# Will this change to a Trainium2 kernel pass its check?

The kernel runs 3 model parts in a row (gemma1b, dsv2, olmo1) on the 8 cores of one Trainium2 chip. It is written with Tile and Bass and kept as a source tree under src/, which a build step joins into one file. The check builds it, runs it in the instruction-level simulator with the race detector on, and compares the outputs with a reference. The source before the change passes.

## The change

~~~diff
--- a/src/gemma1b/out.py
+++ b/src/gemma1b/out.py
@@ -75,7 +75,8 @@
 def _send(k, g, scale, ready):
     k.dve.wait(k.m["x1 gained", g], ready)
     a = tt(k.dve, k.sb[f"h_src{g}"][:], norm_room(k, g)[1], over_tiles(scale, KT), ALU.mult)
-    k.m["hT", g] = k.exchange.gather(k.sb[f"hT{g}"][:], k.sb[f"h_src{g}"][:], "R p k t -> S p R k t", after=[a])
+    before = [k.m["hT", 0]] if g == 1 else []
+    k.m["hT", g] = k.exchange.gather(k.sb[f"hT{g}"][:], k.sb[f"h_src{g}"][:], "R p k t -> S p R k t", after=[a, *before])
     return a
 def second_end(k, g, bank):
     scale = k.sb["n_scale"][:, own(g)]
--- a/src/gemma1b/turn_x.py
+++ b/src/gemma1b/turn_x.py
@@ -1,7 +1,6 @@
 import concourse.bass as bass
 from src.common.kit import ACT, ALU, F32
-from src.common.norms import over_tokens
-from src.common.ops import activate, copy, mm, rsqrt, ts, tt, turn
+from src.common.ops import activate, copy, mm, rsqrt, ts, turn
 from src.gemma1b.config import EPS, KT, OWN
 SHARE = (0, 2, 4, 6, 8)
 TURN = (0, 7, 6)
@@ -22,9 +21,10 @@
     k.pe.wait(k.m["x"][2], k.banks.free[bank])
     for kt in tiles_:
         t = turn(k, k.banks.turn(bank, 128, 128, 128 * (kt - 4 * n)), k.sb["x_tok"][:, 2, bass.ds(kt, 128, step=KT)], k.c["ident"], mark=kt == tiles_[-1])
-    k.dve.wait(t)
-    src = k.banks.turn(bank, 128, 128 * len(tiles_)).rearrange("p (k t) -> p k t", k=len(tiles_))
-    e = tt(k.dve, k.sb["xT"][:, 4 * n : tiles_[-1] + 1, 256:384], src, over_tokens(k.g["g_a"][:, 4 * n : tiles_[-1] + 1], 128), ALU.mult)
+    k.act.wait(t, k.m["g_a"])
+    for kt in tiles_:
+        src, gain = k.banks.turn(bank, 128, 128, 128 * (kt - 4 * n)), k.g["g_a"][:, kt : kt + 1]
+        e = activate(k, k.sb["xT"][:, kt, 256:384], src, ACT.Copy, scale=gain)
     k.banks.free[bank] = e
     k.m.setdefault("xT rest", []).append(e)
 def pick(k):
--- a/src/phases/attention.py
+++ b/src/phases/attention.py
@@ -13,9 +13,9 @@
     inputs.load_tables(k)
     act_tables.use(k, "exp")
     consts.fill(k)
-    inputs.load_own(k)
     inputs.pad(k)
     consts.load_gains(k)
+    inputs.load_own(k)
     consts.load_rotation(k)
     d_inputs.load_small(k)
     consts.load_tables(k)
@@ -29,7 +29,7 @@
     inputs.load_x48(k)
     for k0 in (0, 3, 6):
         inputs.load_up(k, "w_up", 0, k0, k0 + 3)
-    inputs.load_up(k, "w_gate", 1, 0, 5)
+    inputs.load_up(k, "w_gate", 1, 0, 9)
 def turn_and_project_keys(k):
     warm(k, 8, 5)
     consts.first_gain(k)
@@ -50,15 +50,16 @@
         qkv.keys(k, kt)
 def first_queries(k):
     turn_x.token_ew(k, 0, 2)
+    turn_x.own_ew(k, 0, 7)
+    warm(k, 4, 5)
     qkv.scales(k, "k", 0)
     qkv.rotate(k, "k", 0, 0)
-    qkv.project(k, "q", 0)
-    turn_x.own_ew(k, 0, 7)
     qkv.scales(k, "k", 1)
     qkv.rotate(k, "k", 1, 1)
+    qkv.project(k, "q", 0)
+    qkv.scales(k, "q", 0)
+    tables.build_queries(k, 1, 0)
     qkv.turn_rotated(k, "k", 0, 0)
-    tables.build_queries(k, 1, 0)
-    qkv.scales(k, "q", 0)
     qkv.turn_rotated(k, "k", 1, 1)
     qkv.rotate(k, "q", 0, 0)
     turn_x.token_squares(k, 2)
@@ -67,51 +68,48 @@
     qkv.project(k, "v", 0)
     qkv.turn_rotated(k, "q", 0, 0)
     qkv.values(k, 0)
+    turn_x.turn_rest(k, 1, 4)
     attend.scores(k, 0, 2)
+    attend.softmax(k, 0, 2)
     qkv.project(k, "v", 1)
-    turn_x.turn_rest(k, 1, 6)
-    turn_x.turn_rest(k, 2, 4)
+    turn_x.turn_rest(k, 2, 6)
     qkv.values(k, 1)
-    attend.softmax(k, 0, 2)
     turn_x.token_ew(k, 2, 3)
     qkv.project(k, "k", 2)
     attend.turn_probs(k, 0, 5)
     qkv.scales(k, "k", 2)
     attend.mix(k, 0, 7)
-    qkv.rotate(k, "k", 2, 1)
+    qkv.project(k, "q", 1)
     out.partial(k, 0, ((0, 0, 3, False), (2, 3, 2, True), (3, 5, 2, False), (5, 7, 2, True)))
 def second_queries(k):
+    qkv.rotate(k, "k", 2, 1)
     turn_x.own_ew(k, 1, 7)
-    qkv.project(k, "q", 1)
     tables.build_queries(k, 1, 1)
-    qkv.turn_rotated(k, "k", 2, 1)
     qkv.scales(k, "q", 1)
     qkv.rotate(k, "q", 1, 0)
+    qkv.project(k, "v", 2)
+    qkv.turn_rotated(k, "k", 2, 1)
+    qkv.values(k, 2)
     consts.turn_gains(k, 5)
-    turn_x.own_x(k, 0)
-    qkv.project(k, "v", 2)
-    qkv.turn_rotated(k, "q", 1, 0)
-    attend.scores(k, 1, 3)
-    qkv.values(k, 2)
-    attend.softmax(k, 1, 3)
+    turn_x.own_x(k, 2)
 def residual(k):
     out.over_heads(k, 0, 0)
-    out.first_norm(k, 0, 6)
+    out.first_norm(k, 0, 3)
     out.second_start(k, 0)
-    attend.turn_probs(k, 1, 4)
+    qkv.turn_rotated(k, "q", 1, 0)
     out.second_squares(k, 0)
     out.second_start(k, 1)
     out.second_end(k, 0, 7)
-    attend.mix(k, 1, 5)
     out.second_squares(k, 1)
-    out.second_end(k, 1, 6)
-    out.partial(k, 1, ((2, 0, 5, False), (3, 5, 4, True)))
+    attend.scores(k, 1, 3)
+    out.second_end(k, 1, 5)
+    attend.softmax(k, 1, 3)
 def gemma1b_attention(k):
     first_loads(k)
     turn_and_project_keys(k)
     first_queries(k)
-    inputs.load_up(k, "w_gate", 1, 5, 9, k.m["w parts", 0].ready)
-    inputs.load_up(k, "w_up", 1, 0, 9)
+    inputs.load_up(k, "w_up", 1, 0, 9, k.m["w parts", 0].ready)
+    d_inputs.load_kv(k)
     second_queries(k)
     residual(k)
     act_tables.use(k, "gelu")
--- a/src/phases/mlp.py
+++ b/src/phases/mlp.py
@@ -1,13 +1,12 @@
 from src.common import act_tables
 from src.dsv2 import fold
 from src.dsv2 import inputs as d_inputs
-from src.gemma1b import finish, inputs, mlp, out
+from src.gemma1b import attend, finish, inputs, mlp, out
 UP = ((0, 2), (1, 3))
 def stream_for_dsv2(k):
-    d_inputs.load_kv(k, [k.m["hT", 0], k.m["kr", "q", 1], k.m["xo"]])
-    inputs.load_down(k, 0, 3)
+    inputs.load_down(k, 0, 3, k.m["hT", 1].ready)
     inputs.load_down(k, 3, 7)
-    d_inputs.load_tiles(k, "w_q", 0, 16)
+    d_inputs.load_tiles(k, "w_q", 0, 16, [k.m["head scale", "q", 1], k.m["xo"]])
     d_inputs.load_tiles(k, "w_lift", 0, 4)
     d_inputs.load_tiles(k, "w_o", 0, 16)
 def gemma1b_down(k, g, banks=(0, 1, 2)):
@@ -15,11 +14,13 @@
         mlp.down_part(k, g, c, banks[c], c == 1)
 def last_group(k, n):
     return {
-        1: [lambda: fold.turn_tables(k, 7)],
-        4: [lambda: out.late_residual(k, 0, 4, 5)],
-        6: [lambda: out.late_residual(k, 1, 4, 5)],
-        7: [lambda: out.late_residual(k, 2, 4, 5)],
-        8: [lambda: out.late_residual(k, 3, 4, 5)],
+        0: [lambda: attend.turn_probs(k, 1, 4), lambda: attend.mix(k, 1, 5)],
+        1: [lambda: out.partial(k, 1, ((6, 0, 5, False), (7, 5, 4, True)))],
+        3: [lambda: fold.turn_tables(k, 7)],
+        9: [lambda: out.late_residual(k, 0, 4, 5)],
+        11: [lambda: out.late_residual(k, 1, 4, 5)],
+        12: [lambda: out.late_residual(k, 2, 4, 5)],
+        13: [lambda: out.late_residual(k, 3, 4, 5)],
     }.get(n, [])
 def gemma1b_mlp(k):
     up = lambda g, j: mlp.up_tile(k, g, j, UP[j % 2])
@@ -28,7 +29,7 @@
         up(g, j)
         for step in last_group(k, n):
             step()
-        for i in {7: (0,), 8: (1, 2), 9: (3, 4), 10: (5,), 11: (6,), 12: (7,), 13: (8,)}.get(n, ()):
+        for i in {2: (0,), 3: (1,), 4: (2, 3), 5: (4, 5), 6: (6,), 7: (7,), 8: (8,)}.get(n, ()):
             fold.fold_tile(k, "wkv", i)
     act_tables.use(k, "exp")
     d_inputs.pad(k, [k.m["x1", 2], k.m["y_attn", 1]])
~~~

## Review

No result stands before this one. The change moves calls in src/phases/attention.py and src/phases/mlp.py, shifts bank numbers and alters waits. Which files make up the source tree, so that the definitions behind these calls can be opened?

~~~text
$ wc -l src/*
    1 src/NAME
  206 src/build.py
    3 src/common/act_tables.py
   37 src/common/arena.py
   10 src/common/banks.py
   85 src/common/consts.py
   28 src/common/exchange.py
   16 src/common/finished.py
   34 src/common/kit.py
   29 src/common/lanes.py
   38 src/common/norms.py
   28 src/common/ops.py
   23 src/common/softmax.py
   16 src/common/stream.py
    7 src/common/warm.py
   32 src/dsv2/attend.py
    9 src/dsv2/config.py
   42 src/dsv2/fold.py
   33 src/dsv2/inputs.py
   37 src/dsv2/lift.py
   66 src/dsv2/mlp.py
   51 src/dsv2/out.py
   29 src/dsv2/plan.py
   53 src/dsv2/project.py
   11 src/dsv2/rows.py
   40 src/gemma1b/attend.py
   10 src/gemma1b/config.py
   39 src/gemma1b/finish.py
   65 src/gemma1b/inputs.py
   61 src/gemma1b/mlp.py
   98 src/gemma1b/out.py
   28 src/gemma1b/plan.py
   64 src/gemma1b/qkv.py
   20 src/gemma1b/tables.py
   70 src/gemma1b/turn_x.py
   31 src/main.py
   57 src/olmo1/attend.py
    3 src/olmo1/config.py
   14 src/olmo1/inputs.py
   14 src/olmo1/keys.py
   19 src/olmo1/out.py
   16 src/olmo1/plan.py
   47 src/olmo1/project.py
  117 src/phases/attention.py
   83 src/phases/dsv2.py
    4 src/phases/keys.py
   88 src/phases/last.py
   62 src/phases/mlp.py
   13 src/schedule.py
 1987 total
~~~

The listing showed the source tree, with src/phases/mlp.py at 62 lines; mlp.py is the fourth file that the change edits. What is the whole of src/phases/mlp.py before the change, including the banks that its tiles use?

~~~text
$ cat -n src/phases/mlp.py | sed -n '1,62p'
1	from src.common import act_tables
2	from src.dsv2 import fold
3	from src.dsv2 import inputs as d_inputs
4	from src.gemma1b import finish, inputs, mlp, out
5	UP = ((0, 2), (1, 3))
6	def stream_for_dsv2(k):
7	    d_inputs.load_kv(k, [k.m["hT", 0], k.m["kr", "q", 1], k.m["xo"]])
8	    inputs.load_down(k, 0, 3)
9	    inputs.load_down(k, 3, 7)
10	    d_inputs.load_tiles(k, "w_q", 0, 16)
11	    d_inputs.load_tiles(k, "w_lift", 0, 4)
12	    d_inputs.load_tiles(k, "w_o", 0, 16)
13	def gemma1b_down(k, g, banks=(0, 1, 2)):
14	    for c in range(3):
15	        mlp.down_part(k, g, c, banks[c], c == 1)
16	def last_group(k, n):
17	    return {
18	        1: [lambda: fold.turn_tables(k, 7)],
19	        4: [lambda: out.late_residual(k, 0, 4, 5)],
20	        6: [lambda: out.late_residual(k, 1, 4, 5)],
21	        7: [lambda: out.late_residual(k, 2, 4, 5)],
22	        8: [lambda: out.late_residual(k, 3, 4, 5)],
23	    }.get(n, [])
24	def gemma1b_mlp(k):
25	    up = lambda g, j: mlp.up_tile(k, g, j, UP[j % 2])
26	    late = lambda j: mlp.late_tile(k, 2, j, UP[j % 2])
27	    for n, (g, j) in enumerate([(g, j) for js in (range(4), range(4, 7)) for g in (0, 1) for j in js]):
28	        up(g, j)
29	        for step in last_group(k, n):
30	            step()
31	        for i in {7: (0,), 8: (1, 2), 9: (3, 4), 10: (5,), 11: (6,), 12: (7,), 13: (8,)}.get(n, ()):
32	            fold.fold_tile(k, "wkv", i)
33	    act_tables.use(k, "exp")
34	    d_inputs.pad(k, [k.m["x1", 2], k.m["y_attn", 1]])
35	    for n, bank in enumerate((4, 5, 6, 7, 4, 5)):
36	        mlp.down_part(k, n // 3, n % 3, bank, n % 3 == 1)
37	        if n > 2:
38	            fold.fold_tile(k, "wq", n - 3)
39	    d_inputs.zero_down(k)
40	    fold.fold_lift(k)
41	    late(0)
42	    finish.start(k, 0, 7)
43	    fold.fold_tile(k, "wq", 3)
44	    late(1)
45	    finish.end(k, 0, 4)
46	    fold.fold_tile(k, "wq", 4)
47	    late(2)
48	    finish.send(k, 0, 5)
49	    fold.fold_tile(k, "wq", 5)
50	    late(3)
51	    finish.start(k, 1, 6)
52	    fold.fold_tile(k, "wq", 6)
53	    late(4)
54	    finish.end(k, 1, 7)
55	    fold.fold_tile(k, "wq", 7)
56	    fold.fold_tile(k, "wq", 8)
57	    late(5)
58	    finish.send(k, 1, 4)
59	    late(6)
60	    act_tables.use(k, "gelu")
61	    mlp.late_act(k, 2)
62	    act_tables.use(k, "exp")
~~~

src/gemma1b/out.py is edited in _send, and its partial, first_norm and second_end calls get new banks. What do its first 80 lines wait on and write?

~~~text
$ cat -n src/gemma1b/out.py | sed -n '1,80p'
1	from src.common.kit import ALU, F32
2	from src.common.norms import over_tiles, over_tokens, pooled_end, pooled_start, squares, token_scale
3	from src.common.ops import act_copy, copy, mm, tt
4	from src.gemma1b.attend import ROWS
5	from src.gemma1b.config import D, EACH, KT, OWN
6	def partial(k, a, places):
7	    sb, n, src = k.sb, ROWS[a], k.sb[f"w_src{a}"]
8	    k.pe.wait(k.m["mixT", a], k.m["w_o"])
9	    parts = []
10	    for bank, m0, count, on_act in places:
11	        k.pe.wait(k.banks.free[bank])
12	        for m in range(m0, m0 + count):
13	            for half in (0, 1):
14	                t = mm(k, k.banks.acc(bank, 128, n, n * (m - m0)), sb["w_o"][:, half, 128 * m : 128 * m + 128], sb["mixT"][:, half, 128 * a : 128 * a + n],
15	                       half == 0, half == 1, mark=half == 1)
16	        lane = k.act if on_act else k.dve
17	        lane.wait(t)
18	        out = src[:, :, m0 : m0 + count, :].rearrange("p s m t -> p m s t")
19	        y = k.banks.acc(bank, 128, n * count).rearrange("p (m s t) -> p m s t", m=count, s=8)
20	        e = k.banks.free[bank] = act_copy(k, out, y) if on_act else copy(k.dve, out, y)
21	        parts.append(e)
22	    flat = lambda name: sb[f"{name}{a}"][:].rearrange("p s m t -> p s (m t)")
23	    k.m["w parts", a] = k.exchange.scatter(flat("w_dst"), flat("w_src"), "R p S f -> S p R f", after=parts)
24	def over_heads(k, a, bank):
25	    k.pe.wait(k.m["w parts", a], k.banks.free[bank])
26	    n = KT * ROWS[a] // 8
27	    for r in (0, 1):
28	        for h in range(4):
29	            src = k.sb[f"w_dst{a}"][:, 2 * h + r].rearrange("p m t -> p (m t)")
30	            t = mm(k, k.banks.acc(bank, 128, n, n * r), k.c["ident"], src, h == 0, h == 3, mark=h == 3)
31	    k.m["y_attn", a] = t
32	def own(g):
33	    return slice(EACH * g, EACH * g + EACH)
34	def norm_room(k, g):
35	    return k.sb["nsq"][:, :, own(g)], k.sb["yg"][:, :, own(g)]
36	def norm_start(k, g, y, ready, gain):
37	    sq, yg = norm_room(k, g)
38	    a = k.m["norm sq", g] = squares(k, y, ready, sq)
39	    k.dve.wait(a, k.m["gains"])
40	    k.m["norm gained", g] = tt(k.dve, yg, y, over_tokens(gain, EACH), ALU.mult)
41	    return k.m["norm gained", g]
42	def norm_end(k, g, bank):
43	    (sq, yg), scale = norm_room(k, g), k.sb["n_scale"][:, own(g)]
44	    c = token_scale(k, sq, k.m["norm sq", g], scale, D, bank)
45	    k.dve.wait(k.m["norm gained", g], c)
46	    return tt(k.dve, yg, yg, over_tiles(scale, KT), ALU.mult)
47	def _natural(x, count):
48	    return x.rearrange("p k (g t r) -> p g k t r", g=count, r=2)
49	def _gain_first(k, a, y_bank):
50	    sb, first, count = k.sb, 2 * a, 2 - a
51	    cols = slice(EACH * first, EACH * (first + count))
52	    y = k.banks.acc(y_bank, 128, 2 * KT * 8 * count).rearrange("p (r k g t) -> p g k t r", r=2, k=KT, g=count)
53	    sq = [squares(k, y[:, i], k.m["y_attn", a], _natural(sb["nsq"][:, :, cols], count)[:, i]) for i in range(count)]
54	    gain = k.g["g_a2"].unsqueeze(2).unsqueeze(3).to_broadcast([128, KT, EACH // 2, 2])
55	    k.dve.wait(sq, k.m["gains"])
56	    for i in range(count):
57	        out = _natural(sb["yg"][:, :, cols], count)[:, i]
58	        k.m["norm gained", first + i] = k.banks.free[y_bank] = tt(k.dve, out, y[:, i], gain, ALU.mult)
59	    return sq, cols
60	def first_norm(k, y_bank, bank):
61	    sq, cols = _gain_first(k, 0, y_bank)
62	    scale = k.sb.tiny("n_scale", [128, OWN], F32)[:, cols]
63	    k.m["scale1"] = token_scale(k, k.sb["nsq"][:, :, cols], sq, scale, D, bank)
64	def second_start(k, g, scale=None, ready=None):
65	    sb, t, (_, yg) = k.sb, own(g), norm_room(k, g)
66	    k.dve.wait(k.m["norm gained", g], ready or k.m["scale1"])
67	    a = tt(k.dve, yg, yg, over_tiles(sb["n_scale"][:, t] if scale is None else scale, KT), ALU.mult)
68	    k.dve.wait(a, k.m["xo"])
69	    b = k.m["x1", g] = tt(k.dve, sb["x1"][:, :, t], yg, sb["xo"][:, :, t], ALU.add)
70	    k.dve.wait(b)
71	    k.m["x1 gained", g] = tt(k.dve, yg, sb["x1"][:, :, t], over_tokens(k.g["g_m"], EACH), ALU.mult)
72	    return a
73	def second_squares(k, g):
74	    k.m["x1 sq", g] = squares(k, k.sb["x1"][:, :, own(g)], k.m["x1", g], norm_room(k, g)[0])
75	def _send(k, g, scale, ready):
76	    k.dve.wait(k.m["x1 gained", g], ready)
77	    a = tt(k.dve, k.sb[f"h_src{g}"][:], norm_room(k, g)[1], over_tiles(scale, KT), ALU.mult)
78	    k.m["hT", g] = k.exchange.gather(k.sb[f"hT{g}"][:], k.sb[f"h_src{g}"][:], "R p k t -> S p R k t", after=[a])
79	    return a
80	def second_end(k, g, bank):
~~~

out.py and mlp.py were shown: hT sends and load_kv's wait on hT 0, the rotated q 1 and xo. Where does src/dsv2/inputs.py put the kv tiles, and what does it wait on by default?

~~~text
$ cat -n src/dsv2/inputs.py | sed -n '1,33p'
1	import concourse.bass as bass
2	from src.common.consts import Batch
3	from src.common.kit import BF
4	from src.common.stream import tiles
5	from src.dsv2.config import FF, HIDDEN, PAD
6	def load_small(k):
7	    batch = Batch(k, k.pool, "dsv2_small")
8	    for name in ("cos", "sin"):
9	        batch.load(k.sb.tiny(f"d_{name}", [128, 2, 32], BF)[:], k.ins[f"dsv2_{name}"].rearrange("(i p) c -> p i c", p=128))
10	    k.m["dsv2_small"] = batch.mark()
11	def load_kv(k, after=()):
12	    kv, raw = tiles(k.ins["dsv2_w_kv"], 0, 16), k.sb["d_wkv_raw"]
13	    k.m["d_wkv_raw"] = [k.stream.load(raw[:, :, 0:128], kv[:, :, bass.ds((k.sp_pid // 2) * 128, 128)], after),
14	                        k.stream.load(raw[:, :, 128:192], kv[:, :, 512:576])]
15	def load_tiles(k, name, k0, k1, after=()):
16	    out = {"w_q": "d_wq_raw", "w_lift": "d_lift", "w_o": "d_wo"}[name]
17	    k.m.setdefault(("loaded", out), []).append(k.stream.load(k.sb[out][:, k0:k1, :], tiles(k.ins[f"dsv2_{name}"], k0, k1), after))
18	def load_up(k, name, k0, k1, after):
19	    out = k.sb[f"d_{name}"][:, FF * k0 : FF * k1].rearrange("p (k c) -> p k c", c=FF)
20	    k.m.setdefault(f"d_{name}", []).append(k.stream.load(out, tiles(k.ins[f"dsv2_w_{name}"], k0, k1), after))
21	def pad(k, after):
22	    k.pool.wait(after)
23	    for name in ("d_gate", "d_up"):
24	        k.m["d_pad"] = k.pool.done(k.nc.gpsimd.memset(k.sb[name][:, 16 * FF : 16 * FF + PAD], 0.0))
25	def zero_down(k):
26	    for rows in (slice(32, 64), slice(64, 128)):
27	        k.pool.wait(k.pool.last)
28	        k.m["d_down zeros"] = k.pool.done(k.nc.gpsimd.memset(k.sb["d_down"][rows, 5, :], 0.0))
29	def load_down(k, hidden, after):
30	    for j in hidden:
31	        rows = 128 if j < 5 else HIDDEN[5][1]
32	        src = k.ins["dsv2_w_down"][128 * j : 128 * j + rows, :]
33	        k.m.setdefault("d_down", []).append(k.stream.load(k.sb["d_down"][0:rows, j, :], src, [after, k.m["folded"], k.m["d_down zeros"]]))
~~~

Which places, sizes and aliases does src/gemma1b/plan.py give to its tiles?

~~~text
$ grep -rnE '.*' src/gemma1b/plan.py
1:from src.common.kit import BF, F32
2:from src.gemma1b.config import EACH, FF, GROUPS, KT, OWN, PAD
3:BLOCK = 8704
4:def place(k):
5:    row = k.sb.row
6:    row("A", 0, ("x_tok", [128, 3, 1152], BF), ("xT", [128, 9, 384], BF), ("w_k", [128, 9, 256], BF), ("w_v", [128, 9, 256], BF),
7:        ("w_q", [128, 9, 256], BF), ("w_o", [128, 2, 1152], BF),
8:        *((f"w_{way}{a}", [128, 8, 9, 16 - 8 * a], BF) for way in ("src", "dst") for a in (0, 1)))
9:    row("B", 0, ("w_gate", [128, KT * FF + PAD], BF), ("w_up", [128, KT * FF + PAD], BF), ("w_down", [128, 7, 1152], BF))
10:    row("C", 22656, ("junk", [128, 3, 1152], BF), ("x48", [48, 1152], BF))
11:    at = row("D", 0, ("mask", [128, 2, 384], BF), ("cos", [128, 3, 128], BF), ("sin", [128, 3, 128], BF), ("head_gains", [1, 512], BF),
12:             ("ck", [128, 3, 256], F32), ("sk", [128, 3, 256], F32), ("cq", [128, 2, 256], F32), ("sq", [128, 2, 256], F32),
13:             ("kT", [128, 2, 384], BF), ("qT", [128, 2, 192], BF), ("v", [128, 3, 256], BF), ("t1", [128, 2, 256], F32),
14:             ("t2", [128, 2, 256], F32), ("kr", [128, 2, 256], BF), ("prob", [128, 2, 384], F32), ("probn", [128, 2, 384], BF),
15:             ("probT", [128, 3, 192], BF))
16:    at = row("D", at, ("mixT", [128, 2, 192], BF), ("cos_q", [128, 2, 128], BF), ("sin_q", [128, 2, 128], BF))
17:    assert at <= 32768
18:    at = row("D", 32768, ("xo", [128, KT, OWN], BF), ("x1", [128, KT, OWN], F32), ("nsq", [128, KT, OWN], BF), ("yg", [128, KT, OWN], F32))
19:    for g in range(GROUPS):
20:        at = row("D", at, (f"h_src{g}", [128, KT, EACH], BF), (f"yr_src{g}", [128, KT + 2, EACH], BF))
21:    at = row("D", at, ("y0_tok", [16, 1152], BF))
22:    assert at <= 43712
23:    for g in range(GROUPS):
24:        row("D", BLOCK * g + 4096, (f"y_src{g}", [128, 8, KT, EACH], BF), (f"y_dst{g}", [128, 8, KT, EACH], BF))
25:    row("D", BLOCK * 2, ("hT2", [128, 8, KT, EACH], BF), ("hid2", [128, 7, 128], BF), ("gate2", [128, 7, 128], BF))
26:    at = row("D", 43712, *((f"hT{g}", [128, 8, KT, EACH], BF) for g in (0, 1)), *((f"hid{g}", [128, 7, 128], BF) for g in (0, 1)),
27:             ("act1", [128, 2, 128], BF))
28:    assert at <= 58304
~~~

The dsv2 tiles must be laid over the gemma tile places. Which places and sizes does src/dsv2/plan.py give to the kv, query, lift and output tiles?

~~~text
$ grep -rnE '.*' src/dsv2/plan.py
1:from src.common.kit import BF, F32
2:from src.dsv2.config import FF, GROUPS, PAD
3:def place(k):
4:    row = k.sb.row
5:    row("C", 0, ("d_wq", [128, 9, 384], BF), ("d_wkv", [128, 9, 192], BF), ("d_lift", [128, 4, 512], BF), ("d_wo", [128, 16, 256], BF),
6:        ("d_down", [128, 6, 2048], BF))
7:    at = row("C", 24704, ("d_wq_raw", [128, 16, 384], BF), ("d_wkv_raw", [128, 16, 192], BF))
8:    assert at <= k.sb.at["d_down"] + 5 * 4096
9:    row("A", 0, ("d_gate", [128, 16 * FF + PAD], BF), ("d_up", [128, 16 * FF + PAD], BF))
10:    at = row("D", 43712, *((f"yr{h}", [128, 8, 11, 16], BF) for h in (0, 1)),
11:             *((f"kvT{h}", [128, 512], BF) for h in (0, 1)), *((f"kv_src{h}", [128, 64], BF) for h in (0, 1)),
12:             *((f"k_raw{h}", [128, 128], BF) for h in (0, 1)))
13:    at = row("D", at, ("qn", [128, 2, 256], BF), ("q_raw", [128, 256], BF), ("q_rot", [128, 256], BF), ("d_t1", [128, 128], F32),
14:        ("d_t2", [128, 128], F32), ("d_cosT", [128, 256], BF), ("d_sinT", [128, 256], BF), ("d_mix_src", [128, 2, 128], BF),
15:        ("k_rot", [128, 256], BF), ("kn", [128, 2, 256], BF), ("fold", [128, 384], F32))
16:    assert k.sb.at["fold"] == 58304 and at <= 60096
17:    row("D", 60096, ("x2", [128, 2, 256], F32))
18:    row("D", 0, ("lat_sq0", [128, 4, 128], BF), ("lat_r0", [128, 128], F32), ("d_prob0", [128, 2, 128], F32), ("d_probn0", [128, 2, 128], BF),
19:        ("d_probT0", [128, 2, 128], BF), ("d_v", [128, 2, 256], BF), ("d_mix0", [128, 8, 2, 128], BF))
20:    row("D", 8704, ("lat_sq1", [128, 4, 128], BF), ("lat_r1", [128, 128], F32), ("d_probn1", [128, 2, 256], BF), ("d_probT1", [128, 2, 256], BF))
21:    row("D", 13312, ("d_mix1", [128, 8, 2, 128], BF))
22:    row("D", 17408, ("xg1", [128, 8, 258], BF), ("d_prob1", [128, 2, 256], F32))
23:    row("D", 27136, ("xg0", [128, 8, 258], BF), ("xg_src", [128, 2, 258], BF))
24:    row("D", 12288, ("x2_sq", [128, 2, 256], BF))
25:    row("D", 0, ("r2", [128, 256], F32), ("d_a", [128, 6, 128], BF))
26:    row("D", 3584, ("y1_tok", [128, 2, 256], BF), *((f"d_hid{g}", [128, 6, n], BF) for g, (_, n) in enumerate(GROUPS)), ("y1b", [128, 2, 256], BF))
27:    row("D", 8704, *((f"d_y_src{g}", [128, 8, 2, n], BF) for g, (_, n) in enumerate(GROUPS)))
28:    for g, place_ in enumerate((58560, 43712, 32768)):
29:        row("D", place_, (f"d_y_dst{g}", [128, 8, 2, GROUPS[g][1]], BF))
~~~

The plans place junk at C 22656 to 29568, x48 to 31872, d_wq_raw at 24704 and d_wkv_raw at 36992 to 43136, so kv misses both, while d_wq_raw covers x48 and the part of junk from 24704 on. Which lines touch junk, x48, or the marks that guard them?

~~~text
$ grep -rnE 'junk|x48|head scale|"kr"|"xo"|d_wkv_raw|d_wq_raw|row\("C"|"C"' src
src/olmo1/plan.py:5:    row("C", 0, ("o_keys", [128, 4, 16, 128], BF))
src/olmo1/plan.py:6:    at = row("C", 0, ("o_v0", [128, 64, 128], BF), ("y1T", [128, 8, 2, 48], BF), ("o_c", [128, 16, 48], BF), ("o_sq", [128, 16, 48], BF),
src/gemma1b/inputs.py:33:def load_x48(k):
src/gemma1b/inputs.py:34:    x, x48 = k.ins["gemma1b_x"], k.sb["x48"]
src/gemma1b/inputs.py:35:    k.m["x48"] = [k.stream.load(x48[16 * g : 16 * g + 16, :], x[bass.ds(k.sp_pid * 16 + 128 * g, 16), :]) for g in range(GROUPS)]
src/gemma1b/turn_x.py:37:    k.m["x_ssq", i] = activate(k, sb["junk"][:, i, :], sb["x_tok"][:, i, :], ACT.Square, accum=sb["x_ssq"][:, i : i + 1])
src/gemma1b/turn_x.py:66:    k.pe.wait(k.m["x48"], k.banks.free[bank])
src/gemma1b/turn_x.py:68:        t = turn(k, k.banks.turn(bank, 128, OWN, OWN * kt), k.sb["x48"][:, 128 * kt : 128 * kt + 128], k.c["ident"][0:48, 0:48], mark=kt == KT - 1)
src/gemma1b/turn_x.py:70:    k.m["xo"] = k.banks.free[bank] = copy(k.dve, k.sb["xo"][:], k.banks.turn(bank, 128, 432).rearrange("p (k t) -> p k t", k=KT))
src/gemma1b/plan.py:10:    row("C", 22656, ("junk", [128, 3, 1152], BF), ("x48", [48, 1152], BF))
src/gemma1b/plan.py:14:             ("t2", [128, 2, 256], F32), ("kr", [128, 2, 256], BF), ("prob", [128, 2, 384], F32), ("probn", [128, 2, 384], BF),
src/gemma1b/plan.py:18:    at = row("D", 32768, ("xo", [128, KT, OWN], BF), ("x1", [128, KT, OWN], F32), ("nsq", [128, KT, OWN], BF), ("yg", [128, KT, OWN], F32))
src/gemma1b/qkv.py:38:    k.act.wait(k.m["proj", what, i], k.m.get("junk"))
src/gemma1b/qkv.py:39:    a = k.m["junk"] = activate(k, sb["junk"][0:n, 0, 0:256], src, ACT.Square, accum=ssq)
src/gemma1b/qkv.py:42:    k.m["head scale", what, i] = rsqrt(k, rr, rr, ssq, 1.0 / 256, ew[0:n, i : i + 1])
src/gemma1b/qkv.py:46:    dve.wait(k.m["head scale", what, i], k.m["table", what] if what == "k" else k.m["table", what, i], k.m.get(("t free", slot)))
src/gemma1b/qkv.py:48:    t1, t2, kr = sb["t1"][0:n, slot, :], sb["t2"][0:n, slot, :], sb["kr"][0:n, slot, :]
src/gemma1b/qkv.py:54:    k.m["t free", slot] = k.m["kr", what, i] = tt(pool, kr[:, 128:256], t1[:, 128:256], t2[:, 0:128], ALU.add)
src/gemma1b/qkv.py:57:    k.pe.wait(k.m["kr", what, i], k.banks.free[bank])
src/gemma1b/qkv.py:59:        t = turn(k, k.banks.turn(bank, 128, n, n * half), sb["kr"][0:n, slot, 128 * half : 128 * half + 128], k.c["ident"][0:n, 0:n], mark=half == 1)
src/gemma1b/out.py:68:    k.dve.wait(a, k.m["xo"])
src/gemma1b/out.py:69:    b = k.m["x1", g] = tt(k.dve, sb["x1"][:, :, t], yg, sb["xo"][:, :, t], ALU.add)
src/phases/mlp.py:7:    d_inputs.load_kv(k, [k.m["hT", 0], k.m["kr", "q", 1], k.m["xo"]])
src/phases/attention.py:29:    inputs.load_x48(k)
src/common/arena.py:3:ZONES = {"CONST": (0, 8192), "A": (8192, 46080), "B": (54272, 49152), "C": (103424, 47232), "D": (150656, 62176)}
src/dsv2/inputs.py:12:    kv, raw = tiles(k.ins["dsv2_w_kv"], 0, 16), k.sb["d_wkv_raw"]
src/dsv2/inputs.py:13:    k.m["d_wkv_raw"] = [k.stream.load(raw[:, :, 0:128], kv[:, :, bass.ds((k.sp_pid // 2) * 128, 128)], after),
src/dsv2/inputs.py:16:    out = {"w_q": "d_wq_raw", "w_lift": "d_lift", "w_o": "d_wo"}[name]
src/dsv2/plan.py:5:    row("C", 0, ("d_wq", [128, 9, 384], BF), ("d_wkv", [128, 9, 192], BF), ("d_lift", [128, 4, 512], BF), ("d_wo", [128, 16, 256], BF),
src/dsv2/plan.py:7:    at = row("C", 24704, ("d_wq_raw", [128, 16, 384], BF), ("d_wkv_raw", [128, 16, 192], BF))
~~~

Those lines closed kv, since raw at C 36992 lies past junk and x48, and left fold open. Some of the changed waits rest on exchange marks and their ready handles; what does the exchange file in src/common define?

~~~text
$ grep -rnE '.*' src/common/exchange.py
1:from concourse import mybir
2:from src.common.lanes import Mark
3:F32 = mybir.dt.float32
4:class Exchange:
5:    def __init__(self, k):
6:        self.k, self.sends = k, 0
7:        self.all_read = []
8:    def _send(self, after, out, in_, **word):
9:        pool = self.k.pool
10:        pool.wait(after)
11:        n, self.sends = self.sends, self.sends + 1
12:        arrived, read = self.k.tc.alloc_semaphore(f"arrived{n}"), self.k.tc.alloc_semaphore(f"read{n}")
13:        trigger = pool.eng.remote_dma_broadcast_einops(out, in_, remote_sem=arrived, local_sem=read, **word)
14:        mark = Mark(arrived, trigger.ins.remote_sem_inc())
15:        mark.read = Mark(read, pool.eng.remote_dma_broadcast_local_sem_inc)
16:        mark.ready = after
17:        self.all_read.append(mark.read)
18:        return mark
19:    def prime(self):
20:        sb = self.k.sb
21:        if "prime_src" not in sb.tensors:
22:            self.k.m["prime_src"] = self.k.pool.done(self.k.nc.gpsimd.memset(sb.tiny("prime_src", [128, 2], F32)[:], 0.0))
23:        landing = sb.tiny(f"prime{self.sends}", [128, 8, 2], F32)
24:        self.all_read.append(self.gather(landing[:], sb["prime_src"][:], "R p c -> S p R c", after=[self.k.m["prime_src"]]))
25:    def gather(self, out, in_, word, after=()):
26:        return self._send(after, out, in_, repeat=word)
27:    def scatter(self, out, in_, word, after=()):
28:        return self._send(after, out, in_, rearrange=word)
~~~

How does src/common/lanes.py turn a wait on a mark into a semaphore wait, and what does done count?

~~~text
$ cat -n src/common/lanes.py | sed -n '1,29p'
1	class Mark:
2	    def __init__(self, sem, value):
3	        self.sem, self.value = sem, value
4	class Lane:
5	    def __init__(self, tc, eng, name):
6	        self.eng, self.name = eng, name
7	        self.sem = tc.alloc_semaphore(f"lane_{name}")
8	        self.count, self.seen = 0, {}
9	    def done(self, inst):
10	        inst.then_inc(self.sem, 1)
11	        self.count += 1
12	        self.last = Mark(self.sem, self.count)
13	        return self.last
14	    def wait(self, *marks):
15	        want = {}
16	        for m in flat(marks):
17	            if m.value > max(want.get(id(m.sem), (0,))[0], self.seen.get(id(m.sem), 0)):
18	                want[id(m.sem)] = (m.value, m.sem)
19	        for key, (value, sem) in want.items():
20	            self.eng.wait_ge(sem, value)
21	            self.seen[key] = value
22	def flat(marks):
23	    for m in marks:
24	        if m is None:
25	            continue
26	        if isinstance(m, (list, tuple)):
27	            yield from flat(m)
28	        else:
29	            yield m
~~~

What banks, lanes and tiles do fold_tile and turn_tables use, now fold_tile wkv 0 runs before turn_tables?

~~~text
$ cat -n src/dsv2/fold.py | sed -n '1,42p'
1	from src.common.kit import ACT, ALU, BF
2	from src.common.ops import activate, copy, stt, ts, turn
3	def _pairs(out, src, temp):
4	    if out.shape[1] == 192:
5	        return [(out, src, temp)]
6	    by_head = lambda a: a.rearrange("p (h c) -> p h c", h=2)
7	    return [(by_head(out[:, 0:256]), by_head(src)[:, :, 0:128], by_head(temp)[:, :, 0:128]),
8	            (by_head(out[:, 256:384]), by_head(src)[:, :, 128:192], by_head(temp)[:, :, 128:192])]
9	def fold_tile(k, what, j):
10	    sb, dve, g = k.sb, k.dve, k.g["d_a"]
11	    dest, raw, n = sb[f"d_{what}"], sb[f"d_{what}_raw"], {"wkv": 192, "wq": 384}[what]
12	    temp = sb["fold"][:, 0:n]
13	    dve.wait(k.m.get(f"d_{what}_raw"), k.m.get(("loaded", f"d_{what}_raw")), k.m["gains"], k.m.get("folded"))
14	    if j < 7:
15	        a = ts(dve, temp, raw[:, j + 9, :], g[:, j + 9 : j + 10], ALU.mult)
16	        dve.wait(a)
17	    for out, src, t in _pairs(dest[:, j, :], raw[:, j, :], temp):
18	        if j < 7:
19	            a = stt(dve, out, src, g[:, j : j + 1], t, ALU.mult, ALU.add)
20	        else:
21	            a = ts(dve, out, src, g[:, j : j + 1], ALU.mult)
22	    k.m["folded"] = k.m[f"d_{what}"] = a
23	def fold_lift(k):
24	    k.act.wait(k.m["loaded", "d_lift"], k.m["gains"])
25	    for j in range(4):
26	        k.m["d_lift"] = activate(k, k.sb["d_lift"][:, j, :], k.sb["d_lift"][:, j, :], ACT.Copy, scale=k.g["d_c"][:, j : j + 1])
27	def turn_tables(k, bank):
28	    wide = k.sb["fold"][:].bitcast(BF)[:, 0:512].rearrange("p (a b c d) -> p a b c d", a=2, b=2, c=4)
29	    k.pool.wait(k.m["dsv2_small"])
30	    for at, name in enumerate(("cos", "sin")):
31	        for i in (0, 1):
32	            a = copy(k.pool, wide[:, at, i], k.sb[f"d_{name}"][:, i, :].unsqueeze(1).to_broadcast([128, 4, 32]))
33	    k.pe.wait(a, k.banks.free[bank])
34	    for at in (0, 1):
35	        for i in (0, 1):
36	            src = wide[:, at, i].rearrange("p a b -> p (a b)")
37	            t = turn(k, k.banks.turn(bank, 128, 128, 256 * at + 128 * i), src, k.c["ident"], mark=i == 1)
38	    k.act.wait(t)
39	    from_psum = lambda name, at: k.act.done(k.nc.scalar.copy(k.sb[name][:], k.banks.turn(bank, 128, 256, at)))
40	    from_psum("d_cosT", 0)
41	    k.m["d_tables"] = k.banks.free[bank] = from_psum("d_sinT", 256)
42	    k.m["folded"] = t
~~~

fold.py shows that turn_tables writes the fold scratch on pool after waiting only on dsv2_small, while fold_tile uses it as temp on DVE. Which lines of src name fold or the folded mark?

~~~text
$ grep -rnE '"fold"|"folded"|turn_tables|dsv2_small' src
src/phases/mlp.py:18:        1: [lambda: fold.turn_tables(k, 7)],
src/dsv2/inputs.py:7:    batch = Batch(k, k.pool, "dsv2_small")
src/dsv2/inputs.py:10:    k.m["dsv2_small"] = batch.mark()
src/dsv2/inputs.py:33:        k.m.setdefault("d_down", []).append(k.stream.load(k.sb["d_down"][0:rows, j, :], src, [after, k.m["folded"], k.m["d_down zeros"]]))
src/dsv2/plan.py:15:        ("k_rot", [128, 256], BF), ("kn", [128, 2, 256], BF), ("fold", [128, 384], F32))
src/dsv2/plan.py:16:    assert k.sb.at["fold"] == 58304 and at <= 60096
src/dsv2/fold.py:12:    temp = sb["fold"][:, 0:n]
src/dsv2/fold.py:13:    dve.wait(k.m.get(f"d_{what}_raw"), k.m.get(("loaded", f"d_{what}_raw")), k.m["gains"], k.m.get("folded"))
src/dsv2/fold.py:22:    k.m["folded"] = k.m[f"d_{what}"] = a
src/dsv2/fold.py:27:def turn_tables(k, bank):
src/dsv2/fold.py:28:    wide = k.sb["fold"][:].bitcast(BF)[:, 0:512].rearrange("p (a b c d) -> p a b c d", a=2, b=2, c=4)
src/dsv2/fold.py:29:    k.pool.wait(k.m["dsv2_small"])
src/dsv2/fold.py:42:    k.m["folded"] = t
~~~

Does src/common/kit.py give any order between pool and DVE besides Lane.wait?

~~~text
$ cat -n src/common/kit.py | sed -n '1,34p'
1	from concourse import mybir
2	from src.common.arena import Arena
3	from src.common.banks import Banks
4	from src.common.exchange import Exchange
5	from src.common.finished import Finished
6	from src.common.lanes import Lane
7	from src.common.stream import Stream
8	BF = mybir.dt.bfloat16
9	F32 = mybir.dt.float32
10	I32 = mybir.dt.int32
11	ALU = mybir.AluOpType
12	ACT = mybir.ActivationFunctionType
13	X = mybir.AxisListType.X
14	class Kit:
15	    def __init__(self, tc, ins, outs):
16	        self.tc, self.nc, self.ins, self.outs = tc, tc.nc, ins, outs
17	        nc = tc.nc
18	        self.pe = Lane(tc, nc.tensor, "pe")
19	        self.act = Lane(tc, nc.scalar, "act")
20	        self.dve = Lane(tc, nc.vector, "dve")
21	        self.pool = Lane(tc, nc.gpsimd, "pool")
22	        self.sp = Lane(tc, nc.sync, "sp")
23	        self.banks = Banks(nc)
24	        self.sb = Arena(nc)
25	        self.stream = Stream(self)
26	        self.exchange = Exchange(self)
27	        self.finished = Finished(self)
28	        self.m = {}
29	        self.g = {}
30	        self.c = {}
31	    def read_core_index(self):
32	        nc = self.nc
33	        self.sp_pid, self.pool_pid = nc.sync.partition_id(), nc.gpsimd.partition_id()
34	        self.pe_parity, self.dve_pid = nc.tensor.partition_id() % 2, nc.vector.partition_id()
~~~

The fold grep gave fold_tile (fold.py 12) and turn_tables (line 28). kit.py builds the lanes, banks, arena, stream, exchange and finished objects and itself adds no order between pool and DVE.

## Verdict

1. The change runs fold_tile wkv 0 at n = 2 and turn_tables at n = 3 of gemma1b_mlp; before, turn_tables ran at n = 1 and the first fold tile at n = 7.
2. Both use the scratch "fold" (D 58304). For wkv 0, fold_tile writes and reads columns 0 to 191 in F32 on DVE (768 bytes, fold.py 12 to 21). turn_tables writes the first 512 BF16 values (1024 bytes) on pool (lines 28 to 32).
3. Before, turn_tables set "folded" to its PE transpose (line 42), and fold_tile waited on it (line 13). Now fold_tile 0 finds no such mark, and turn_tables waits on dsv2_small alone (line 29). The pool's last earlier wait, on the copies of partial 1, was emitted at n = 1, before fold_tile 0. Nothing orders the temp accesses of fold_tile 0 on DVE with the pool writes or the PE reads. This weighs most and fires.
4. load_kv without waits is closed: d_wkv_raw is C 36992 to 43136, x48 ends at 31872. d_wq_raw keeps xo and the last junk writer through head scale q 1.

Forecast: data race.

## The check

~~~text
tile_stack_gemma1b_dsv2_olmo1.py: 47 modules, 1829 lines
E   concourse.bass_interp.WorkerRaceCondition: Worker process crashed during simulation: 1 (exit code 1), 2 (exit code 1), 3 (exit code 1), 4 (exit code 1), 5 (exit code 1), 6 (exit code 1), 7 (exit code 1), 8 (exit code 1)
E   Worker 1 raised bass_rust.RaceCondition: Single-core race (core 0)
E   WRITE(timed_kernel/fold_181) without proper synchronization with prior op WRITE(timed_kernel/fold_181) which is Pool instruction #45, but this WRITE is only synchronized with Pool instructions through #44.
E   Prior Instruction I-1004 :  PL TensorCopy wait:S[dsv2_small]>=32 out=[dt.bfloat16@timed_kernel/fold_181_set:[[768, 128], [1, 128]]] in=[dt.bfloat16@timed_kernel/d_cos_287_set:[[64, 128], [0, 4], [1, 32]]]  update:S[lane_pool]++1 layer=timed_kernel
E   Current Instruction I-974 : DVE TensorScalarPtr wait:S[stream0]>=32 out=[dt.float32@timed_kernel/fold_181_set:[[384, 128], [1, 192]]] in=[dt.bfloat16@timed_kernel/d_wkv_raw_160_set+1728:[[3072, 128], [1, 192]], dt.float32@timed_kernel/gains_712_set+36:[[67, 128], [1, 1]]] op0=AluOpType.mult reverse0=False op1=AluOpType.bypass reverse1=False apply_transpose=False is_tensor_scalar_addr=False is_scalar_tensor_tensor=False is_tensor_tensor_scan=False negate_second_output=False  update:S[lane_dve]++1 layer=timed_kernel
E   Prior WRITE AP: PhysicalAccessPattern(ap=[[768, 128], [1, 128]], offset=0, dtype=dt.bfloat16, dynamic_ap_info=None, memref='timed_kernel/fold_181', memsetref='timed_kernel/fold_181_set', shape_register=None, bass_ap=None)
E   Current WRITE AP: PhysicalAccessPattern(ap=[[384, 128], [1, 192]], offset=0, dtype=dt.float32, dynamic_ap_info=None, memref='timed_kernel/fold_181', memsetref='timed_kernel/fold_181_set', shape_register=None, bass_ap=None)
E   Shadow view of prior WRITE:596
E   Shadow view of current WRITE:625
E   Prior Instruction Traceback:
E     File "test_sim_stack_gemma1b_dsv2_olmo1.py", line 1161, in test_tile_stack_gemma1b_dsv2_olmo1
E       _rtest()
E     File "test_sim_stack_gemma1b_dsv2_olmo1.py", line 867, in test_tile_stack_gemma1b_dsv2_olmo1
E       _ret = tile_stack_gemma1b_dsv2_olmo1_kernel(tc, ins, outs)
E     File "src/main.py:26, in tile_stack_gemma1b_dsv2_olmo1_kernel
E       schedule__run(k)
E     File "src/schedule.py:5, in schedule__run
E       phases_mlp__gemma1b_mlp(k)
E     File "src/phases/mlp.py:31, in phases_mlp__gemma1b_mlp
E       step()
E     File "src/phases/mlp.py:19, in <lambda>
E     File "src/dsv2/fold.py:32, in dsv2_fold__turn_tables
E       a = common_ops__copy(k.pool, wide[:, at, i], k.sb[f"d_{name}"][:, i, :].unsqueeze(1).to_broadcast([128, 4, 32]))
E     File "src/common/ops.py:26, in common_ops__copy
E       return lane.done(lane.eng.tensor_copy(out=out, in_=a))
E   Current Instruction Traceback:
E     File "test_sim_stack_gemma1b_dsv2_olmo1.py", line 1161, in test_tile_stack_gemma1b_dsv2_olmo1
E       _rtest()
E     File "test_sim_stack_gemma1b_dsv2_olmo1.py", line 867, in test_tile_stack_gemma1b_dsv2_olmo1
E       _ret = tile_stack_gemma1b_dsv2_olmo1_kernel(tc, ins, outs)
E     File "src/main.py:26, in tile_stack_gemma1b_dsv2_olmo1_kernel
E       schedule__run(k)
E     File "src/schedule.py:5, in schedule__run
E       phases_mlp__gemma1b_mlp(k)
E     File "src/phases/mlp.py:33, in phases_mlp__gemma1b_mlp
E       dsv2_fold__fold_tile(k, "wkv", i)
E     File "src/dsv2/fold.py:15, in dsv2_fold__fold_tile
E       a = common_ops__ts(dve, temp, raw[:, j + 9, :], g[:, j + 9 : j + 10], common_kit__ALU.mult)
E     File "src/common/ops.py:17, in common_ops__ts
E       return lane.done(lane.eng.tensor_scalar(out=out, in0=a, scalar1=s1, scalar2=None, op0=op0))
E   caused by RuntimeError: in instruction I-974: OpDebugInfo(OpDebugInfoData { op_name: None, tensorizer_id: None, filename: Some("tile_stack_gemma1b_dsv2_olmo1.py"), lineno: Some(294), bass_funcname: Some("common_ops__ts"), kernel_name: Some("test_tile_stack_gemma1b_dsv2_olmo1:timed_kernel"), 
E   (The other workers' errors are in this exception's `raised`, and on stderr.)
1 failed
~~~

## Finding the cause

The run named the pair asked about: the DVE write of fold by fold_tile against the pool copy of turn_tables, reported as a single-core race. The patch lets turn_tables wait on the last fold tile as well. Does the check then pass, or does it name another pair?

Worker 1 raised RaceCondition on core 0: the DVE TensorScalarPtr I-974 (fold.py line 15, fold_tile) and the Pool TensorCopy I-1004 (fold.py line 32, turn_tables) both write the scratch tile fold without order. The change to mlp.py starts fold_tile wkv 0 at n = 2, while last_group holds turn_tables at n = 3. fold_tile 0 therefore finds no folded mark at line 13, which turn_tables sets at line 42, and turn_tables waits at line 29 on dsv2_small alone. Before the change turn_tables came at n = 1 and the first fold tile at n = 7, so the mark of the PE transpose ordered them.

~~~diff
--- a/src/dsv2/fold.py
+++ b/src/dsv2/fold.py
@@ -26,7 +26,7 @@
         k.m["d_lift"] = activate(k, k.sb["d_lift"][:, j, :], k.sb["d_lift"][:, j, :], ACT.Copy, scale=k.g["d_c"][:, j : j + 1])
 def turn_tables(k, bank):
     wide = k.sb["fold"][:].bitcast(BF)[:, 0:512].rearrange("p (a b c d) -> p a b c d", a=2, b=2, c=4)
-    k.pool.wait(k.m["dsv2_small"])
+    k.pool.wait(k.m["dsv2_small"], k.m.get("folded"))
     for at, name in enumerate(("cos", "sin")):
         for i in (0, 1):
             a = copy(k.pool, wide[:, at, i], k.sb[f"d_{name}"][:, i, :].unsqueeze(1).to_broadcast([128, 4, 32]))
~~~

The pool copies now start after the last DVE instruction of fold_tile 0, and fold_tile 1 still waits for the PE transposes through folded. The race on fold goes away, and the check likely passes with the new order of fold tiles kept.

~~~text
tile_stack_gemma1b_dsv2_olmo1.py: 47 modules, 1829 lines
Relative error of output 0 in the simulator: 5.175e-03
Relative error of output 1 in the simulator: 6.809e-03
Relative error of output 2 in the simulator: 7.753e-03
1 passed
~~~

## Why

The change to src/phases/mlp.py put fold_tile wkv 0 at n = 2, ahead of turn_tables at n = 3. Both write the scratch tile fold: fold_tile on DVE (src/dsv2/fold.py line 15), turn_tables on pool (line 32). fold_tile 0 found no folded mark, and turn_tables waited on dsv2_small alone, so the two writes had no order. The check raised RaceCondition on core 0, naming DVE I-974 and Pool I-1004. With only k.m.get("folded") added to the pool wait, the check passed, which bears out this cause.

To carry away: in the two versions that passed, whichever of turn_tables and the first fold_tile came later waited on the folded mark of the earlier; in the one that failed, turn_tables came later without that wait.

Read before the verdict: src/phases/mlp.py:1-62, src/gemma1b/out.py:1-80, src/dsv2/inputs.py:1-33, src/common/lanes.py:1-29, src/dsv2/fold.py:1-42, src/common/kit.py:1-34.
